# Will this change to a Trainium2 kernel pass its check?

The kernel runs 3 model parts in a row (gemma, jetmoe, whisper) on the 8 cores of one Trainium2 chip. It is written with Tile and Bass and kept as a source tree under src/, which a build step joins into one file. The check builds it, runs it in the instruction-level simulator with the race detector on, and compares the outputs with a reference. The source before the change passes.

## The change

~~~diff
--- a/src/common/exchange.py
+++ b/src/common/exchange.py
@@ -73,15 +73,16 @@
         every = [piece for parity in range(2) for _, pieces in moves(parity) for piece in pieces]
         self._sent(lane, 16, [src for _, src in every])
         self.cc.wait_inc(arrived, 16, acquire=[dst for dst, _ in every])
-    def to_root(self, parts):
+    def to_root(self, parts, everyone=False):
         arrivals = [self._begin(False)[0] for _ in parts]
         for core in arms(self.tc, [POOL]):
             for arrived, (slot, src, landing) in zip(arrivals, parts):
-                if core.rank:
+                if core.rank or everyone:
                     how = dict(dma_engine_mask=core.engines_to(0), **core.target(0))
                     self.cc.remote_dma(slot(core.rank), src, remote_sem=arrived, local_sem=None, **how)
-                else:
-                    self.cc.wait_inc(arrived, increments_to_root(), acquire=landing)
+            for arrived, (slot, src, landing) in zip(arrivals, parts):
+                if not core.rank:
+                    self.cc.wait_inc(arrived, increments_to_root(everyone), acquire=landing)
         self._sent()
     def _settle_oldest(self):
         lane = self.unread[0][0]
--- a/src/common/ring.py
+++ b/src/common/ring.py
@@ -10,9 +10,9 @@
         self.fed, self.freed, self.issued = sems.ring("fed", n), sems.get("freed"), sems.get("issued")
         self.n, self.pieces, self.slots = n, list(pieces), {}
         self.used = {}
-    def feed(self, name, numbers):
+    def feed(self, name, numbers, after=None):
         sync = self.nc.sync
-        with section(self.tc, name) as done:
+        with section(self.tc, name, after) as done:
             done(self.issued, 1, *(self.slots[slot] for slot in sorted({i % self.n for i in numbers})))
             sync.sem_inc(self.issued, 1)
             for i in numbers:
--- a/src/common/topology.py
+++ b/src/common/topology.py
@@ -24,11 +24,11 @@
     for arm in tc.SwitchCoreId(engines, n=ARMS):
         yield Core(arm)
 @cache
-def increments_to_root():
+def increments_to_root(everyone):
     sums = {}
     for i in range(ARMS):
         core = Core(ArmIdentity(i, n=ARMS))
-        if core.rank:
+        if core.rank or everyone:
             chip = (core.arm.node_id_4, core.arm.logical // N_CORES)
             sums[chip] = sums.get(chip, 0) + core.engines_to(0).bit_count()
     (total,) = set(sums.values())
--- a/src/gemma/down.py
+++ b/src/gemma/down.py
@@ -24,7 +24,7 @@
     k.ex_out.scatter_blocks(k.got[t][:], part[:])
 def finish(k, t):
     nc, r, got, pair = k.nc, k.r[t], k.got[t], k.pair
-    combine(nc, got[:, 0:4, :], got[:, 0:4, :], got[:, 4:8, :], ALU.add)
+    k.arrived = combine(nc, got[:, 0:4, :], got[:, 0:4, :], got[:, 4:8, :], ALU.add)
     combine(nc, pair[:], got[:, 0:2, :], got[:, 2:4, :], ALU.add)
     combine(nc, k.y2[:], pair[:, 0, :], pair[:, 1, :], ALU.add)
     nc.vector.tensor_tensor_reduce(
--- a/src/jetmoe/body.py
+++ b/src/jetmoe/body.py
@@ -36,21 +36,23 @@
         "squares:0 transpose:0 gather:0 take:0",
         "squares:1 transpose:1 gather:1 take:1 norms:0:2 preload:silu products:0",
         "activate:0 products:1 activate:1",
-        "squares:2 transpose:2 gather:2 take:2 norms:2:3 products:2 activate:2",
+        "squares:2 transpose:2 gather:2 take:2 norms:2:3 turn:0 turn:1 products:2 activate:2 turn:2",
     )
     play(k, order[step], STAGES)
+    if step == TB - 1:
+        k.hidden = shared_gather_send(k, slice(0, step * P))
 def last_tile(k):
     take_tile(k, TB - 1)
     play(k, f"norms:{TB - 1}:{TB} prepare_scales scales gathered:{ND - 1}:{ND}", STAGES)
+def connect_hidden(k):
+    k.hidden_tiles()
+    k.ex_hidden = open_exchange(k, [k.hs_all], 4, 0, "b", patient=False)
 def connect(k, following):
     k.received_tiles(following)
-    remote = [k.hs_all, k.s_recv, *k.y_recv, k.following]
+    remote = [k.s_recv, *k.y_recv, k.following]
     k.ex = open_exchange(k, remote, SENDS, 7, "a", patient=False)
 def shared_expert(k):
-    order = f"""
-        products:3 turn:0 gathered:0:4 turn:1 load_slots gathered:4:8 turn:2 gathered:8:{BLOCKS_BEFORE}
-    """
-    play(k, order, STAGES)
+    play(k, f"products:3 gathered:0:4 load_slots gathered:4:{BLOCKS_BEFORE}", STAGES)
 def gate_section(k, p):
     nc = k.nc
     with section(k.tc, "gate") as done:
@@ -100,11 +102,11 @@
 def routed_expert(k):
     p = k.p
     gate_section(k, p)
-    hidden = shared_gather_send(k)
+    k.hidden += shared_gather_send(k, slice((TB - 1) * P, TB * P))
     load_window_starts(k)
     up_start_section(k, p)
-    for arrival in hidden:
-        k.ex.arrive(arrival)
+    for arrival in k.hidden:
+        k.ex_hidden.arrive(arrival)
     up_section(k, p)
     k.free("hs_all")
 def overflow_check(k):
--- a/src/jetmoe/combine.py
+++ b/src/jetmoe/combine.py
@@ -24,21 +24,22 @@
         pairs = [(k.weigh[:, u, :], k.y_recv[i][:, u, cols]) for u in range(2)]
         accumulate(k.nc, ob, pairs, start=False, skip_group_check=True)
     for cols, ob, which in sum_places(k, g):
-        take(k.nc, which, k.near[i][0:OWN, 0, cols], ob)
+        take(k.nc, which, k.own[i][:, cols], ob)
 def collect(k):
-    def part(i, near, far):
+    def part(i, own, near, far):
         def slot(rank):
             if rank < IN_SBUF[i]:
                 return near[ts(rank % 2, OWN), rank // 2, :]
             return far[ts(rank - IN_SBUF[i], OWN), :]
-        return slot, near[0:OWN, 0, :], [near[:]] + ([far[:, :]] if far is not None else [])
+        return slot, own[:], [near[:]] + ([far[:, :]] if far is not None else [])
     look_back(k.nc, k.following, on=POOL)
-    k.ex_root.to_root([part(i, *both) for i, both in enumerate(zip(k.near, k.far))])
+    k.ex_root.to_root([part(i, *three) for i, three in enumerate(zip(k.own, k.near, k.far))], everyone=True)
+    k.free("own")
 def hand_on(k, i):
     cols, width = batch_columns(i), k.following.shape[1]
     if cols.start < width:
         n = min(cols.stop, width) - cols.start
-        hand_over(k.ex, k.following, k.near[i][0:OWN:TB, 0, 0:n], slice(cols.start, cols.start + n))
+        hand_over(k.ex, k.following, k.own[i][0:OWN:TB, 0:n], slice(cols.start, cols.start + n))
 def store(k):
     for core in arms(k.tc, [SP]):
         for i, (near, far) in enumerate(zip(k.near, k.far)) if core.rank == 0 else ():
--- a/src/jetmoe/config.py
+++ b/src/jetmoe/config.py
@@ -32,7 +32,7 @@
 SEND_BEHIND = 2 * N_PIECES + COMPLETE[0] + 1
 FSJ = FSL // 16
 DSL = D // N_CORES
-SENDS = 3 + len(BATCHES) + 2
+SENDS = 1 + len(BATCHES) + 2
 def batch_columns(i):
     first, (last, n) = GROUPS[BATCHES[i][0]][0], GROUPS[BATCHES[i][-1]]
     return slice(first * P, (last + n) * P)
--- a/src/jetmoe/layer.py
+++ b/src/jetmoe/layer.py
@@ -25,21 +25,22 @@
         self.squares = []
         self.sg_s = self.small("sg_s", [P, FSL], F32)
         self.hs = [self.tile(region, f"hs{b}", [P, FSL]) for b, region in enumerate(("small", "small", "more"))]
+    def hidden_tiles(self):
+        self.hsT, self.hs_all = self.tile("hsT", "hsT", [P, 2, T]), self.tile("hs_all", "hs_all", [P, FSJ, T])
     def received_tiles(self, following):
         self.free("gates")
         self.following = self.tile("next", "next_x", following)
         tile = self.tile
-        self.hs_all = tile("hs_all", "hs_all", [P, FSJ, T])
         self.s_recv = tile("s_recv", "s_recv", [OWN, D])
         self.y_recv = [tile("y_recv", f"y_recv{i}", [P, 2, batch_width(i)]) for i in range(len(BATCHES))]
-        self.hsT = tile("hsT", "hsT", [P, 2, T])
         self.hs_last = tile("last", "hs_last", [P, FSL])
         self.sg_last = tile("last", "sg_last", [P, FSL], F32)
         self.s_send = tile("s_send", "s_send", [P, TB, DSL])
     def finished_tiles(self):
-        self.near, self.far = [], []
+        self.own, self.near, self.far = [], [], []
         for i, in_sbuf in enumerate(IN_SBUF):
             n, rows = batch_width(i), T - in_sbuf * OWN
+            self.own.append(self.tile("own", f"own{i}", [OWN, n]))
             self.near.append(self.tile("near", f"near{i}", [P, in_sbuf // 2, n]))
             self.far.append(self.nc.dram_tensor(f"far{i}", [rows, n], BF16) if rows else None)
         self.finished = [*self.near, *(far[:, :] for far in self.far if far is not None)]
--- a/src/jetmoe/overflow.py
+++ b/src/jetmoe/overflow.py
@@ -115,8 +115,8 @@
 def replace_rows(k, total):
     for here, there in owned(k, total):
         k.nc.sync.dma_start(out=here, in_=there)
-    for i, near in enumerate(k.near):
-        k.nc.vector.tensor_copy(near[0:OWN, 0, :], k.dense_own[:, batch_columns(i)])
+    for i, own in enumerate(k.own):
+        k.nc.vector.tensor_copy(own[:], k.dense_own[:, batch_columns(i)])
     x = k.tile("dense", "dense_next", k.following.shape, F32)
     k.nc.sync.dma_start(out=x[:], in_=total[0 : x.shape[0], 0 : x.shape[1]])
     k.nc.vector.tensor_copy(k.following[:], x[:])
--- a/src/jetmoe/plan.py
+++ b/src/jetmoe/plan.py
@@ -15,6 +15,7 @@
     s_recv=area("H2", 0, 4096),
     y_recv=area("A B", 0, 8192),
     near=area("E", 0, 8704),
+    own=area("H2", 19520, 4096),
     sg=area("H2", 4736, 14784),
     hid=area("D1", 0, 7392),
     yw=area("D1", 7392, 8192),
--- a/src/jetmoe/shared.py
+++ b/src/jetmoe/shared.py
@@ -22,10 +22,11 @@
     )
     if p is not None:
         mult.then_inc(p.tile3, 1)
-def turned_place(k):
-    return k.bank[6][:].bitcast(BF16)[:, 2 * (STRIDE + 2) : 2 * (STRIDE + 2) + 2 * P]
+def turned_place(k, b):
+    bank, at = (6, 2 * (STRIDE + 2)) if b == TB - 1 else (7, 2 * P * b)
+    return k.bank[bank][:].bitcast(BF16)[:, at : at + 2 * P]
 def shared_turn(k, b, p=None):
-    nc, tb, hs = k.nc, turned_place(k), k.hs[b] if p is None else k.hs_last
+    nc, tb, hs = k.nc, turned_place(k, b), k.hs[b] if p is None else k.hs_last
     if p is not None:
         nc.tensor.wait_ge(p.tile3, 2)
     turn = transpose_all(
@@ -38,14 +39,14 @@
     copy = take(nc, ACT, k.hsT[0:FSB, 1, ts(b, P)], tb[0:FSB, P : 2 * P])
     if p is not None:
         copy.then_inc(p.tile3, 1)
-def shared_gather_send(k):
+def shared_gather_send(k, tokens):
     nj = P // 16
     return [
-        k.ex.everyone(
-            k.hs_all[:, js, :], src, "R (j i) f -> S (R i) j f", sizes={"j": js.stop - js.start}, tracked=False,
+        k.ex_hidden.everyone(
+            k.hs_all[:, js, tokens], src, "R (j i) f -> S (R i) j f", sizes={"j": js.stop - js.start}, tracked=False,
             later=True,
         )
-        for src, js in ((k.hsT[:, 0, :], slice(0, nj)), (k.hsT[0:FSB, 1, :], slice(nj, FSJ)))
+        for src, js in ((k.hsT[:, 0, tokens], slice(0, nj)), (k.hsT[0:FSB, 1, tokens], slice(nj, FSJ)))
     ]
 def shared_down_place(k):
     return k.bank[N_BANKS - 1][:, 512 - DSL : 512]
--- a/src/schedule.py
+++ b/src/schedule.py
@@ -30,9 +30,8 @@
         gemma_body.output(gemma, beside_output(gemma, moe, routing))
         jetmoe_body.last_tile(moe)
         store_rows(gemma, NT - 1)
-        feed(moe, (3, 11))
         gemma.ex_out.settle()
-        gemma.free("late", "rows", "sums", "pair", "got", "parts", "x1_own")
+        gemma.free("late", "rows", "sums", "pair", "parts", "x1_own")
         jetmoe_body.connect(moe, [P, TEXT_WIDTH])
         jetmoe_body.shared_expert(moe)
         moe.free("ws")
@@ -48,9 +47,9 @@
         moe.map.let_go()
         moe.free(*(region for region in moe.map.regions if region not in ("near", "next")))
         whisper_body.token_path(text, lambda: collect(moe), lambda: store_moe(moe))
-def feed(moe, slots, pieces=None):
+def feed(moe, slots, pieces=None, after=None):
     moe.slots(*slots)
-    moe.ring.feed(f"ring{slots[0]}", pieces or slots)
+    moe.ring.feed(f"ring{slots[0]}", pieces or slots, after)
 def beside_units(moe, routing):
     def between(n):
         if n == NT:
@@ -77,6 +76,10 @@
             moe.x_own = gemma.own
             moe.input_tiles()
             gemma.spare = spare_columns(moe)
+        elif t == NT + 1:
+            gemma.free("got")
+            feed(moe, (3, 11), after=gemma.arrived)
+            jetmoe_body.connect_hidden(moe)
         elif t == NT + 2:
             store_rows(gemma, 2)
         if t >= NT - 1:
--- a/src/whisper/loads.py
+++ b/src/whisper/loads.py
@@ -33,7 +33,6 @@
     k.w_cv = [tile("w_cv", f"w_cv{n}", [P, 5, 320]) for n in range(2)]
     k.mem += [tile("memT", "mem3", [P, D])] + [tile("frames_last", f"mem{f}", [P, D]) for f in (4, 5)]
     k.w_oO = tile("frames_last", "w_oO", [P, N_CORES, CW])
-    k.w_cq = tile("w_cq", "w_cq", [P, NK, CW])
     memr = tiles_of(ins["mem"][:, :])
     wck, wcv = runs(ins["w_ck"][:, :]), runs(ins["w_cv"][:, :])
     wo = ins["w_o"][:, :].rearrange("(i r) c -> r i c", r=320)
@@ -47,11 +46,13 @@
     w_o += [load(k.w_oC, mid, k.w_oC[:].rearrange("p q c -> p (q c)"))]
     k.stream.section("ld_whisper", [mem(0), *halves(k.w_ck, wck), mem(1), *qkv])
     k.next_loads = [*w_o, mem(2), mem(3)]
-    k.middle_loads = [[mem(4), load(k.w_cq, runs(ins["w_cq"][:, :])), mem(5)], halves(k.w_cv, wcv)]
+    k.middle_loads = [[mem(4), mem(5)], halves(k.w_cv, wcv)]
 def next_loads(k):
     k.stream.section("ld_whisper2", k.next_loads, after=k.mark["x"], in_flight=lambda i: IN_FLIGHT)
 def late_weights(k):
     ins = k.ins
+    k.w_cq = k.tile("w_cq", "w_cq", [P, NK, CW])
+    k.middle_loads[0].insert(1, load(k.w_cq, runs(ins["w_cq"][:, :])))
     k.w_coO = k.tile("w_out", "w_coO", [P, N_CORES, CW])
     k.w_coC = k.tile("w_out", "w_coC", [64, 4, CW])
     wco = ins["w_co"][:, :].rearrange("(i r) c -> r i c", r=320)
~~~

## Review

The diff places own at H2 offset 19520 in src/jetmoe/plan.py, moves hsT and hs_all to an earlier creation, and frees got before ring slots 3 and 11 are fed. Which areas hold these names, and which other regions share their bytes?

~~~text
$ cat -n src/jetmoe/plan.py | sed -n '1,80p'
1	from src.common.arena import SLOT, area
2	from src.common.hw import ACT, DVE
3	REGIONS = dict(
4	    gates=area("A", 4416, 160),
5	    small=area("H1", 0, 2 * SLOT),
6	    ws=area("D2", 4608, 11264),
7	    hT=area("D0", 4768 + SLOT, 5376),
8	    last=area("C", 2 * SLOT, 1056),
9	    more=area("H2", 4096, 640),
10	    xT=area("D1", 0, 16384),
11	    hsT=area("D1", 16384, 2048),
12	    s_send=area("D2", 2 * SLOT, 2048),
13	    hs_all=area("F", 0, 11264),
14	    next=area("F", 11264, 2560),
15	    s_recv=area("H2", 0, 4096),
16	    y_recv=area("A B", 0, 8192),
17	    near=area("E", 0, 8704),
18	    sg=area("H2", 4736, 14784),
19	    hid=area("D1", 0, 7392),
20	    yw=area("D1", 7392, 8192),
21	    y_send=area("F G", 13920, 8192),
22	    slot0=area("H1", 2 * SLOT, SLOT),
23	    slot1=area("C", 0, SLOT),
24	    slot2=area("C", SLOT, SLOT),
25	    slot3=area("D0", 4768, SLOT),
26	    slot4=area("D3", 0, SLOT),
27	    slot5=area("D3", SLOT, SLOT),
28	    slot6=area("H0", 0, SLOT),
29	    slot7=area("H0", SLOT, SLOT),
30	    slot8=area("H0", 2 * SLOT, SLOT),
31	    slot9=area("D2", 0, SLOT),
32	    slot10=area("D2", SLOT, SLOT),
33	    slot11=area("E", 0, SLOT),
34	    dense=area("C"),
35	    dense_w=area("H1", 2 * SLOT, SLOT),
36	)
37	BANKS = dict(route=6, weigh=7)
38	DOWN_BANKS = ((0, 3), (3, 3), (6, 3), (9, 3), (12, 2), (14, 2))
39	CUT_BANKS = ({DVE: 0, ACT: 1}, {DVE: 2, ACT: 3}, {DVE: 4}, {ACT: 5})
40	TURN_BANKS = ((6, 7), (6, 7), (0, 1), (4, 5))
41	SUM_BANKS = ({DVE: 2, ACT: 3}, {DVE: 6, ACT: 7}, {DVE: 0}, {ACT: 1})
~~~

The plan, printed before the change, shows hs_all in area F from 0, hsT in D1 from 16384, and slot3 and slot11 in D0 and E; the diff adds own in H2 from 19520. Which regions of the other kernels lie in D0, D1, E, F and H2, how long are the areas, and what is SLOT?

~~~text
$ grep -rnE 'area\(|^SLOT|AREAS|SLOT =|SIZES|BANKS? ?=' src
src/jetmoe/config.py:18:PER_BANK = 3
src/jetmoe/plan.py:4:    gates=area("A", 4416, 160),
src/jetmoe/plan.py:5:    small=area("H1", 0, 2 * SLOT),
src/jetmoe/plan.py:6:    ws=area("D2", 4608, 11264),
src/jetmoe/plan.py:7:    hT=area("D0", 4768 + SLOT, 5376),
src/jetmoe/plan.py:8:    last=area("C", 2 * SLOT, 1056),
src/jetmoe/plan.py:9:    more=area("H2", 4096, 640),
src/jetmoe/plan.py:10:    xT=area("D1", 0, 16384),
src/jetmoe/plan.py:11:    hsT=area("D1", 16384, 2048),
src/jetmoe/plan.py:12:    s_send=area("D2", 2 * SLOT, 2048),
src/jetmoe/plan.py:13:    hs_all=area("F", 0, 11264),
src/jetmoe/plan.py:14:    next=area("F", 11264, 2560),
src/jetmoe/plan.py:15:    s_recv=area("H2", 0, 4096),
src/jetmoe/plan.py:16:    y_recv=area("A B", 0, 8192),
src/jetmoe/plan.py:17:    near=area("E", 0, 8704),
src/jetmoe/plan.py:18:    sg=area("H2", 4736, 14784),
src/jetmoe/plan.py:19:    hid=area("D1", 0, 7392),
src/jetmoe/plan.py:20:    yw=area("D1", 7392, 8192),
src/jetmoe/plan.py:21:    y_send=area("F G", 13920, 8192),
src/jetmoe/plan.py:22:    slot0=area("H1", 2 * SLOT, SLOT),
src/jetmoe/plan.py:23:    slot1=area("C", 0, SLOT),
src/jetmoe/plan.py:24:    slot2=area("C", SLOT, SLOT),
src/jetmoe/plan.py:25:    slot3=area("D0", 4768, SLOT),
src/jetmoe/plan.py:26:    slot4=area("D3", 0, SLOT),
src/jetmoe/plan.py:27:    slot5=area("D3", SLOT, SLOT),
src/jetmoe/plan.py:28:    slot6=area("H0", 0, SLOT),
src/jetmoe/plan.py:29:    slot7=area("H0", SLOT, SLOT),
src/jetmoe/plan.py:30:    slot8=area("H0", 2 * SLOT, SLOT),
src/jetmoe/plan.py:31:    slot9=area("D2", 0, SLOT),
src/jetmoe/plan.py:32:    slot10=area("D2", SLOT, SLOT),
src/jetmoe/plan.py:33:    slot11=area("E", 0, SLOT),
src/jetmoe/plan.py:34:    dense=area("C"),
src/jetmoe/plan.py:35:    dense_w=area("H1", 2 * SLOT, SLOT),
src/jetmoe/plan.py:37:BANKS = dict(route=6, weigh=7)
src/jetmoe/plan.py:38:DOWN_BANKS = ((0, 3), (3, 3), (6, 3), (9, 3), (12, 2), (14, 2))
src/jetmoe/plan.py:39:CUT_BANKS = ({DVE: 0, ACT: 1}, {DVE: 2, ACT: 3}, {DVE: 4}, {ACT: 5})
src/jetmoe/plan.py:40:TURN_BANKS = ((6, 7), (6, 7), (0, 1), (4, 5))
src/jetmoe/plan.py:41:SUM_BANKS = ({DVE: 2, ACT: 3}, {DVE: 6, ACT: 7}, {DVE: 0}, {ACT: 1})
src/whisper/plan.py:3:    frames=area("D3"),
src/whisper/plan.py:4:    memT=area("H0"),
(89 lines in all)
~~~

The result stopped at 40 of 89 lines before the Gemma plan and did not show SLOT or the area lengths. Src/jetmoe/plan.py imports SLOT from src/common/arena.py; which regions of all kernels lie in C, D0, D1, E, F and H2, and how is an area sized?

~~~text
$ grep -rnE '^ +[A-Za-z0-9_]+=area\("([A-Z0-9]+ )*(C|D0|D1|E|F|H2)( [A-Z0-9]+)*"|^SLOT|^ *\(?"?(H2|D0|D1|E|F)"?[=:,]|^def area' src
src/jetmoe/plan.py:7:    hT=area("D0", 4768 + SLOT, 5376),
src/jetmoe/plan.py:8:    last=area("C", 2 * SLOT, 1056),
src/jetmoe/plan.py:9:    more=area("H2", 4096, 640),
src/jetmoe/plan.py:10:    xT=area("D1", 0, 16384),
src/jetmoe/plan.py:11:    hsT=area("D1", 16384, 2048),
src/jetmoe/plan.py:13:    hs_all=area("F", 0, 11264),
src/jetmoe/plan.py:14:    next=area("F", 11264, 2560),
src/jetmoe/plan.py:15:    s_recv=area("H2", 0, 4096),
src/jetmoe/plan.py:17:    near=area("E", 0, 8704),
src/jetmoe/plan.py:18:    sg=area("H2", 4736, 14784),
src/jetmoe/plan.py:19:    hid=area("D1", 0, 7392),
src/jetmoe/plan.py:20:    yw=area("D1", 7392, 8192),
src/jetmoe/plan.py:21:    y_send=area("F G", 13920, 8192),
src/jetmoe/plan.py:23:    slot1=area("C", 0, SLOT),
src/jetmoe/plan.py:24:    slot2=area("C", SLOT, SLOT),
src/jetmoe/plan.py:25:    slot3=area("D0", 4768, SLOT),
src/jetmoe/plan.py:33:    slot11=area("E", 0, SLOT),
src/jetmoe/plan.py:34:    dense=area("C"),
src/whisper/plan.py:6:    frames_last=area("D0", 4768, SLOT),
src/whisper/plan.py:8:    vectors=area("F", 0, 11264),
src/whisper/plan.py:9:    w_cq=area("H2", 19520, 3200),
src/whisper/plan.py:11:    w_down=area("C", 0, 12800),
src/whisper/plan.py:12:    probs=area("D1"),
src/whisper/plan.py:13:    far=area("F G", 13920, 13728),
src/whisper/plan.py:15:    tokens=area("H2", 0, 19520),
src/whisper/plan.py:16:    x1=area("C", 12800, 5184),
src/whisper/plan.py:17:    x2=area("D0", 4768 + SLOT, 5472),
src/gemma/plan.py:5:    mid=area("C"),
src/gemma/plan.py:6:    x=area("D0"),
src/gemma/plan.py:7:    xT=area("D1"),
src/gemma/plan.py:10:    wo=area("E"),
src/gemma/plan.py:11:    h2=area("F"),
src/gemma/plan.py:15:    w2=area("H2"),
src/gemma/plan.py:16:    w_down=area("D0 D1 D2", 0, 41472),
src/gemma/plan.py:18:    hid=area("E"),
src/gemma/plan.py:19:    sums=area("C", 2 * SLOT, 1152),
src/gemma/plan.py:20:    pair=area("H2", 0, 2304),
src/gemma/plan.py:21:    got=area("F"),
src/gemma/plan.py:23:    own=area("D0", 0, 4608),
src/gemma/plan.py:24:    next=area("H2", 4736, 18432),
(48 lines in all)
~~~

Whisper's w_cq covers H2 from 19520 for 3200 bytes, the first 3200 of the 4096 bytes of the new own; Gemma's got is area F, where hs_all goes; Gemma's w_down lies in D0 D1 D2 from 0 for 41472 bytes, where slot3 and hsT go. In which order does src/schedule.py free and allocate these?

~~~text
$ cat -n src/schedule.py | sed -n '1,80p'
1	from src.common.hw import P, POOL
2	from src.common.order import run
3	from src.gemma import body as gemma_body
4	from src.gemma.config import NT
5	from src.gemma.down import keep_own, store as store_rows
6	from src.gemma.layer import Gemma
7	from src.jetmoe import body as jetmoe_body
8	from src.jetmoe.combine import collect, store as store_moe
9	from src.jetmoe.config import D as MOE_WIDTH, TB
10	from src.jetmoe.dispatch import spare_columns
11	from src.jetmoe.layer import Jetmoe
12	from src.jetmoe.loads import load_gates, load_shared, load_shared_down
13	from src.jetmoe.route import route
14	from src.whisper import body as whisper_body
15	from src.whisper.config import D as TEXT_WIDTH, T as TEXT_TOKENS
16	from src.whisper.layer import Whisper
17	def schedule(program):
18	    with program.tc.manual_schedule():
19	        gemma = Gemma(program, program.outs[0])
20	        gemma_body.prologue(gemma)
21	        gemma_body.attention(gemma)
22	        moe = Jetmoe(program, program.outs[1], gemma.own_rows)
23	        gemma_body.projection_and_norm(gemma)
24	        gemma_body.first_units(gemma)
25	        load_gates(moe)
26	        load_shared(moe)
27	        feed(moe, range(4, 9))
28	        routing = route(moe)
29	        gemma_body.other_units(gemma, beside_units(moe, routing))
30	        gemma_body.output(gemma, beside_output(gemma, moe, routing))
31	        jetmoe_body.last_tile(moe)
32	        store_rows(gemma, NT - 1)
33	        feed(moe, (3, 11))
34	        gemma.ex_out.settle()
35	        gemma.free("late", "rows", "sums", "pair", "got", "parts", "x1_own")
36	        jetmoe_body.connect(moe, [P, TEXT_WIDTH])
37	        jetmoe_body.shared_expert(moe)
38	        moe.free("ws")
39	        feed(moe, (9, 10), [i for i in range(9, len(moe.ring.pieces)) if i != 11])
40	        gemma.free("next")
41	        moe.routed_tiles()
42	        keep_own(gemma)
43	    jetmoe_body.routed_expert(moe)
44	    text = Whisper(program, program.outs[2], moe.following[0:TEXT_TOKENS, :])
45	    with program.tc.manual_schedule():
46	        jetmoe_body.down_and_sums(moe, lambda: whisper_body.first_stages(text))
47	        gemma.map.close()
48	        moe.map.let_go()
49	        moe.free(*(region for region in moe.map.regions if region not in ("near", "next")))
50	        whisper_body.token_path(text, lambda: collect(moe), lambda: store_moe(moe))
51	def feed(moe, slots, pieces=None):
52	    moe.slots(*slots)
53	    moe.ring.feed(f"ring{slots[0]}", pieces or slots)
54	def beside_units(moe, routing):
55	    def between(n):
56	        if n == NT:
57	            moe.program.rank(POOL)
58	        elif n == 2 * NT:
59	            feed(moe, (0,))
60	            load_shared_down(moe)
61	        elif n > 2 * NT:
62	            run(routing, 1)
63	    return between
64	def beside_output(gemma, moe, routing):
65	    def between(t):
66	        if t == 0:
67	            feed(moe, (1, 2))
68	            run(routing, 1)
69	        elif t == 1:
70	            run(routing)
71	        elif t == 2:
72	            store_rows(gemma, 0)
73	        elif t == NT - 1:
74	            store_rows(gemma, 1)
75	            gemma.own_tile()
76	            moe.x = [tile[:, 0:MOE_WIDTH] for tile in gemma.next]
77	            moe.x_own = gemma.own
78	            moe.input_tiles()
79	            gemma.spare = spare_columns(moe)
80	        elif t == NT + 2:
~~~

The schedule frees got at line 35 after the settle at line 34; the change frees it at t == NT + 1 inside between. Called from gemma_body.output, between(t) must be placed against down.finish. Where are got, parts, ex_out, NT, between and w_down used in src/gemma?

~~~text
$ grep -rnE 'got|ex_out|^NT|beside|between\(|free\(|def |w_down|x1_own|spare|bank' src/gemma/down.py
10:def send_x1(k):
11:    k.ex_out.scatter_rows(k.x1_own[:], k.x1[:])
12:def make_gain(k):
14:def down(k, t, beside):
17:        k.ex_out.release(part)
20:        accumulate(k.nc, y[:], [(k.hid[t, n // 3][:, n % 3, :], k.w_down[n][:, lo:hi]) for n in range(FC // P)])
22:        for end in beside.get(c, ()):
24:    k.ex_out.scatter_blocks(k.got[t][:], part[:])
25:def finish(k, t):
26:    nc, r, got, pair = k.nc, k.r[t], k.got[t], k.pair
27:    combine(nc, got[:, 0:4, :], got[:, 0:4, :], got[:, 4:8, :], ALU.add)
28:    combine(nc, pair[:], got[:, 0:2, :], got[:, 2:4, :], ALU.add)
36:    if k.spare is None:
39:        ps, how = k.spare[:, t : t + 1], dict(start=False, skip_group_check=True)
43:    scaled_sum(nc, k.rows_out[t][:], k.y2[:], r[:, 5:6], k.x1_own[:, t, :])
44:    hand_over_blocks(k.ex_out, k.next[t][:], k.rows_out[t][:])
46:def store(k, t):
50:def keep_own(k):
~~~

The got tile of the diff is written by scatter_blocks in src/gemma/down.py and read in finish. The body of src/gemma/body.py holds the output loop; at which stage relative to down.finish does between(NT + 1) run, and which banks and regions are then live?

~~~text
$ cat -n src/gemma/body.py | sed -n '50,129p'
50	    k.steps = steps = tokens(k, q=project_q, a=attend, o=output_projection)
51	    for u in range(2):
52	        steps |= {f"k{u}": project_k(k, u), f"v{u}": project_v(k, u), f"rot{u}": rotary_tables(k, u)}
53	    order = """
54	        k0* v0* xx:2 xx:3 stats:2 stats:3 rot0 k1* rot0* rotate:0 scale:1 v1* rot1
55	        q0* rot1* q1 a0 q1* a0 q2 a1 a0* rotate:1 q2* a1 q3 q3 gains a1* a2 q3* o0 a2 a3 o0* a2*
56	    """
57	    play(k, order, STAGES, steps)
58	def projection_and_norm(k):
59	    order = """
60	        share:0:y a3 o1 a3* o1* load_up share:1:y warm:4:6 residual:0 o2 input:0 share:0:x o2* residual:1 o3 share:2:y
61	        input:1 share:1:x o3*
62	    """
63	    play(k, order, STAGES, k.steps)
64	def first_units(k):
65	    k.hidden_tiles()
66	    steps = tokens(k, s=mlp_scale) | {f"u{t}": gate_up(k, 0, t, t) for t in range(NT)}
67	    order = """
68	        u0 share:3:y residual:2 u0 input:2 share:2:x residual:3 u0 s0 input:3 share:3:x load_second u1 s0* u0* u1 s1 u1
69	        s1* u1* u2 u2 u2 s2
70	    """
71	    play(k, order, STAGES, steps)
72	    load_gate_up(k, 2, None)
73	    load_down(k)
74	    load_owned_gain(k)
75	    play(k, "u3 s2* u2* u3 s3 u3 s3* u3*", STAGES, steps)
76	    k.ex.settle()
77	    k.free("w0", "mix")
78	def other_units(k, between):
79	    for n in range(NT, 3 * NT):
80	        g, t = divmod(n, NT)
81	        gate_up_pipeline(k, g, t, n)
82	        if n == 2 * NT - 1:
83	            k.free("w1")
84	        between(n)
85	def output(k, between):
86	    k.output_tiles()
87	    make_gain(k)
88	    k.ex_out = open_exchange(k, [k.x1_own, *k.got, *k.next], 2 * NT + 1, 4, "c")
89	    send_x1(k)
90	    ends = [finish(k, t) for t in range(NT)]
91	    for t in range(NT):
92	        down(k, t, {1: ends[t - 2 : t - 1], 2: ends[t - 1 : t]} if t else {})
93	        between(t)
94	    run(ends[NT - 2])
95	    between(NT)
96	    run(ends[NT - 1], 1)
97	    between(NT + 1)
98	    run(ends[NT - 1])
99	    between(NT + 2)
~~~

Output runs one step of ends[NT - 1] before between(NT + 1) and the rest after, with line numbers 96 to 98. Which operations of down.finish precede the yield there, does the reader of got lie before it, and what is k.spare used for at lines 36 to 40?

~~~text
$ cat -n src/gemma/down.py | sed -n '1,56p'
1	from src.common.exchange import hand_over_blocks
2	from src.common.hw import ACT, ALU, DVE, P, SP, ts
3	from src.common.norms import power
4	from src.common.order import run
5	from src.common.products import accumulate, combine, product, scaled_sum, take
6	from src.common.topology import arms
7	from src.common.vectors import one_plus
8	from src.gemma.config import CHUNKS, COLS, D, EPS, FC, NT, OWN
9	TAKES = (DVE, ACT, DVE, ACT, ACT)
10	def send_x1(k):
11	    k.ex_out.scatter_rows(k.x1_own[:], k.x1[:])
12	def make_gain(k):
13	    k.g_m2 = one_plus(k, "late", "g_m2", k.g_m2_raw[:], [P, COLS])
14	def down(k, t, beside):
15	    part = k.parts[t % 2]
16	    if t >= 2:
17	        k.ex_out.release(part)
18	    for c, (lo, hi) in enumerate(CHUNKS):
19	        y = k.psum("y2", [P, hi - lo], turn=len(CHUNKS) * t + c)
20	        accumulate(k.nc, y[:], [(k.hid[t, n // 3][:, n % 3, :], k.w_down[n][:, lo:hi]) for n in range(FC // P)])
21	        take(k.nc, TAKES[c], part[:, lo:hi], y[:])
22	        for end in beside.get(c, ()):
23	            run(end, 1)
24	    k.ex_out.scatter_blocks(k.got[t][:], part[:])
25	def finish(k, t):
26	    nc, r, got, pair = k.nc, k.r[t], k.got[t], k.pair
27	    combine(nc, got[:, 0:4, :], got[:, 0:4, :], got[:, 4:8, :], ALU.add)
28	    combine(nc, pair[:], got[:, 0:2, :], got[:, 2:4, :], ALU.add)
29	    combine(nc, k.y2[:], pair[:, 0, :], pair[:, 1, :], ALU.add)
30	    nc.vector.tensor_tensor_reduce(
31	        out=k.rows_out[t][:], in0=k.y2[:], in1=k.y2[:], scale=1.0 / D, scalar=0.0, op0=ALU.mult, op1=ALU.add,
32	        accum_out=r[:, 8:9],
33	    )
34	    combine(nc, k.y2[:], k.y2[:], k.g_m2[:], ALU.mult)
35	    yield
36	    if k.spare is None:
37	        ps, how = k.psum("sum_y2", [P, 1])[:], {}
38	    else:
39	        ps, how = k.spare[:, t : t + 1], dict(start=False, skip_group_check=True)
40	    product(nc, ps, k.same[:].rearrange("p c i -> p (c i)"), r[:, 8:9], **how)
41	    nc.vector.tensor_scalar_add(r[:, 4:5], ps, EPS)
42	    power(nc, r[:, 5:6], r[:, 4:5], k.c.minus_half[:])
43	    scaled_sum(nc, k.rows_out[t][:], k.y2[:], r[:, 5:6], k.x1_own[:, t, :])
44	    hand_over_blocks(k.ex_out, k.next[t][:], k.rows_out[t][:])
45	    k.stream.store((k.own_rows[ts(t, P), :], k.rows_out[t][:]))
46	def store(k, t):
47	    for core in arms(k.tc, [SP]):
48	        if core.rank == 0:
49	            k.stream.store((k.out[ts(t, P), :], k.next[t][:]))
50	def keep_own(k):
51	    k.nc.vector.memset(k.own[:], 0.0)
52	    for t in range(NT):
53	        rows = k.own[32 * t : 32 * t + OWN, :].rearrange("i (c f) -> i c f", f=COLS)
54	        k.stream.store((rows, k.own_rows[ts(t, P), :].rearrange("(c i) f -> i c f", i=OWN)))
~~~

Got is last read at line 28, before the yield at line 35, so it is freed after the reads are issued; k.spare holds PSUM columns, of which finish writes column t with start=False at lines 39 and 40. Src/schedule.py line 79 takes it from spare_columns in src/jetmoe/dispatch.py. In which bank and columns does it lie, against the new bank 7 turns?

~~~text
$ cat -n src/jetmoe/dispatch.py | sed -n '1,75p'
1	from src.common.hw import ACT, ALU, BF16, DVE, F32, P, ts
2	from src.common.norms import power, square_sum
3	from src.common.products import accumulate, take, take_blocks, transpose_all
4	from src.common.ring import Sums, spans
5	from src.common.sync import no_wait
6	from src.common.vectors import feature_blocks, split_high_low
7	from src.jetmoe.config import CAP, D, EPS, ND, PER_BANK, STRIDE, TB
8	def sum_squares(k, b):
9	    junk = k.hT[:].rearrange("p j s -> p (j s)")[:, 0:D]
10	    k.squares.append(square_sum(k.nc, k.x[b], k.ssq[:, b : b + 1], junk))
11	def norm_scales(k, first, end):
12	    tiles = slice(first, end)
13	    k.nc.vector.tensor_scalar(
14	        out=k.ssq[:, tiles], in0=k.ssq[:, tiles], scalar1=1.0 / D, scalar2=EPS, op0=ALU.mult, op1=ALU.add
15	    )
16	    power(k.nc, k.rstd[:, tiles], k.ssq[:, tiles], k.c.minus_half[:].to_broadcast([P, end - first]))
17	def half_bank(k, h):
18	    return k.bank[(0, 7)[h]][:].bitcast(BF16).rearrange("p (j t) -> p j t", j=ND // 2)
19	def transpose_tile(k, b):
20	    x = feature_blocks(k.x[b], ND)
21	    transpose_all(k.nc, k.c.ident[:], [(half_bank(k, j // 8)[:, j % 8, :], x[:, j, :]) for j in range(ND)])
22	def evacuate_tile(k, b, *act):
23	    for h in range(2):
24	        js, which = ts(h, ND // 2), ACT if h in act else DVE
25	        take_blocks(k.nc, which, k.xT[:, js, ts(b, P)], half_bank(k, h), k.gT[:, js], wide=which == DVE)
26	def gathered(k):
27	    return Sums(k.bank[1:], spans(ND + 2, PER_BANK), CAP, STRIDE)
28	def spare_columns(k):
29	    return gathered(k)[ND + 1]
30	def gather_tile(k, b):
31	    sums, x = gathered(k), feature_blocks(k.x[b], ND)
32	    for j in range(ND):
33	        k.nc.tensor.matmul(
34	            sums[j], x[:, j, :], k.pick[:, b, :],
35	            start=b == 0 and sums.opens(j), stop=b == TB - 1, skip_group_check=True,
36	        )
37	def slot_scales_prepare(k):
38	    terms = [k.small(name, [P, TB]) for name in ("rs_hi", "rs_lo")]
39	    split_high_low(k.nc, [term[:] for term in terms], k.rstd[:])
40	    k.rs_wide = k.small("rs_wide", [P, 2, TB, P])
41	    for n, term in enumerate(terms):
42	        take(k.nc, DVE, k.rs_wide[:, n], term[:].rearrange("p (b o) -> p b o", o=1).to_broadcast([P, TB, P]))
43	def slot_scales(k):
44	    out = gathered(k)[ND + 1]
45	    accumulate(k.nc, out, [(k.rs_wide[:, n // TB, n % TB, :], k.pick[:, n % TB, :]) for n in range(2 * TB)])
46	    k.slot_rstd = k.small("slot_rstd", [P, CAP], F32)
47	    take(k.nc, DVE, k.slot_rstd[:], out)
48	def evacuate_gathered(k, js, signal=None):
49	    for j in js:
50	        done = k.nc.vector.scalar_tensor_tensor(
51	            k.hT[:, j, :], gathered(k)[j], k.gT[:, j : j + 1], k.slot_rstd[:], ALU.mult, ALU.mult
52	        )
53	        if signal is not None:
54	            done.then_inc(signal, 1)
55	            continue
56	        for square in k.squares:
57	            no_wait(k.tc, done, square, "the slots' scales come from the squares already")
~~~

With three sums per bank from bank 1, spare is entry ND + 1; its bank follows ND, unread, and half_bank uses banks 0 and 7. Bank 7 thus carries transpose:2's transposes before the new turns. In src/jetmoe/shared.py, of the diff, which banks do products, activate and turn use, and what else shares bank 7?

~~~text
$ cat -n src/jetmoe/shared.py | sed -n '1,75p'
1	from src.common.hw import ACT, AF, ALU, BF16, N_BANKS, N_CORES, P, ts
2	from src.common.products import accumulate, take, transpose_all
3	from src.jetmoe.config import DSL, FSA, FSB, FSJ, FSL, ND, STRIDE, TB
4	def shared_bank(k, b):
5	    return k.bank[(0, 7)[b % 2]]
6	def shared_products(k, b):
7	    out = shared_bank(k, b)[:, 0 : 2 * FSL].rearrange("p (n f) -> p n f", n=2)
8	    accumulate(k.nc, out, [(k.xT[:, j, ts(b, P)], k.ws[:, :, j, :]) for j in range(ND)])
9	def shared_activate(k, b, p=None):
10	    nc, bank = k.nc, shared_bank(k, b)
11	    rs = k.rstd[:, b : b + 1]
12	    def by_block(ap):
13	        return ap.rearrange("p (i j) -> p j i", j=FSJ)
14	    sg, hs = (k.sg_s, k.hs[b]) if p is None else (k.sg_last, k.hs_last)
15	    act = nc.scalar.activation(sg[:], bank[:, 0:FSL], AF.Silu, scale=rs)
16	    if p is not None:
17	        act.then_inc(p.tile3, 1)
18	        nc.vector.wait_ge(p.tile3, 1)
19	    mult = nc.vector.scalar_tensor_tensor(
20	        hs[:].rearrange("p (j i) -> p j i", j=FSJ), by_block(bank[:, FSL : 2 * FSL]), rs, by_block(sg[:]),
21	        ALU.mult, ALU.mult,
22	    )
23	    if p is not None:
24	        mult.then_inc(p.tile3, 1)
25	def turned_place(k):
26	    return k.bank[6][:].bitcast(BF16)[:, 2 * (STRIDE + 2) : 2 * (STRIDE + 2) + 2 * P]
27	def shared_turn(k, b, p=None):
28	    nc, tb, hs = k.nc, turned_place(k), k.hs[b] if p is None else k.hs_last
29	    if p is not None:
30	        nc.tensor.wait_ge(p.tile3, 2)
31	    turn = transpose_all(
32	        nc, k.c.ident[:], [(tb[:, 0:P], hs[:, 0:FSA]), (tb[0:FSB, P : 2 * P], hs[:, FSA:FSL])]
33	    )
34	    if p is not None:
35	        turn.then_inc(p.tile3, 1)
36	        nc.scalar.wait_ge(p.tile3, 3)
37	    take(nc, ACT, k.hsT[:, 0, ts(b, P)], tb[:, 0:P])
38	    copy = take(nc, ACT, k.hsT[0:FSB, 1, ts(b, P)], tb[0:FSB, P : 2 * P])
39	    if p is not None:
40	        copy.then_inc(p.tile3, 1)
41	def shared_gather_send(k):
42	    nj = P // 16
43	    return [
44	        k.ex.everyone(
45	            k.hs_all[:, js, :], src, "R (j i) f -> S (R i) j f", sizes={"j": js.stop - js.start}, tracked=False,
46	            later=True,
47	        )
48	        for src, js in ((k.hsT[:, 0, :], slice(0, nj)), (k.hsT[0:FSB, 1, :], slice(nj, FSJ)))
49	    ]
50	def shared_down_place(k):
51	    return k.bank[N_BANKS - 1][:, 512 - DSL : 512]
52	def shared_down_products(k, p, b):
53	    for j in range(FSJ):
54	        mm = k.nc.tensor.matmul(
55	            shared_down_place(k), k.hs_all[:, j, ts(b, P)], k.wsd[:, j, :],
56	            start=False, stop=j == FSJ - 1, skip_group_check=True,
57	        )
58	        p(mm, *[p.summed] * (j == FSJ - 1))
59	def take_shared_rows(k, p):
60	    nc = k.nc
61	    for b in range(TB):
62	        nc.scalar.wait_ge(p.summed, b + 1)
63	        copy = take(nc, ACT, k.s_send[:, b, :], shared_down_place(k))
64	        if b < TB - 1:
65	            copy.then_inc(p.taken, 1)
66	            nc.scalar.wait_ge(p.taken, b + 1)
67	            copy = nc.scalar.activation(shared_down_place(k), k.c.zero_columns(DSL), AF.Copy)
68	        copy.then_inc(p.sent, 1)
69	def shared_rows_exchange(k):
70	    rows = k.s_recv[:].rearrange("m (r f) -> m r f", r=N_CORES)
71	    k.ex.everyone(rows, k.s_send[:], rearrange="R (S i) b f -> S (i b) R f", tracked=False)
~~~

Bank 7 turns fill float columns 0 to 383, products use banks 0 and 7, and shared_down_place adds in bank 7 with start=False; line 67 zeroes it after tiles 0 to 2 are taken, but how it starts for tile 0 was not shown. The heaviest matter is lanes and sends in src/common/exchange.py of the diff: what does _sent() record when to_root passes no source, and how are lanes and the hidden sends counted and released?

~~~text
$ cat -n src/common/exchange.py | sed -n '14,93p'
14	        self.tc, self.block, self.patient = tc, block, patient
15	        self.cc = block.__enter__()
16	        slots = list(self.cc.sems)[spare:]
17	        self.arrivals, self.lanes = slots[:sends], slots[sends:]
18	        self.unread = []
19	    def _begin(self, tracked):
20	        lane = None
21	        if tracked:
22	            lane = self.lanes.pop(0)
23	            self.lanes.append(lane)
24	            while self.patient and any(u[0] is lane for u in self.unread):
25	                self._settle_oldest()
26	        return self.arrivals.pop(0), lane
27	    def _sent(self, lane=None, count=0, srcs=()):
28	        if lane is not None:
29	            self.unread.append((lane, count, list(srcs)))
30	        if self.block is not None:
31	            self.block.__exit__(None, None, None)
32	            self.block = None
33	    def meet(self, *outs):
34	        self.cc.wait_entry_barrier(synchronizes=[o[:] for o in outs])
35	        self._sent()
36	    def everyone(self, dst, src, repeat=None, tracked=True, later=False, **pattern):
37	        arrived, lane = self._begin(tracked)
38	        if repeat is not None:
39	            pattern["repeat"] = repeat
40	        inc = self.cc.remote_dma_broadcast_einops(dst, src, remote_sem=arrived, local_sem=lane, **pattern)
41	        self._sent(lane, self.tc.nc.gpsimd.remote_dma_broadcast_local_sem_inc, [src])
42	        if later:
43	            return arrived, inc, dst
44	        self.arrive((arrived, inc, dst))
45	    def gather(self, dst, src):
46	        self.everyone(dst, src, _pattern("R p -> S p R", src))
47	    def gather_rows(self, dst, src):
48	        self.everyone(dst, src, _pattern("R p -> S (R p)", src))
49	    def gather_in_turn(self, dst, src):
50	        self.everyone(dst, src, _pattern("R i -> S (i R)", src))
51	    def scatter(self, dst, src, **how):
52	        return self.everyone(dst, src, rearrange=_pattern("R (S i) -> S i R", src), **how)
53	    def scatter_rows(self, dst, src, **how):
54	        sizes = dict(i=src.shape[0] // N_CORES)
55	        return self.everyone(dst, src, rearrange=_pattern("R (S i) -> S (R i)", src), sizes=sizes, **how)
56	    def scatter_blocks(self, dst, src, **how):
57	        i, blocks = src.shape[0] // N_CORES, src.rearrange("p (c f) -> p c f", c=N_CORES)
58	        return self.everyone(dst, blocks, rearrange="R (S i) c f -> S (c i) R f", sizes=dict(i=i), **how)
59	    def arrive(self, arrival):
60	        slot, inc, dst = arrival
61	        self.cc.wait_inc(slot, inc, acquire=[dst])
62	    def pair(self, moves):
63	        arrived, lane = self._begin(True)
64	        share = 16 // len(moves(0))
65	        for core in arms(self.tc, [POOL]):
66	            self.cc.remote_dma_fused(
67	                [
68	                    core.transfer(core.rank ^ flip, range(n * share, (n + 1) * share), pieces, arrived)
69	                    for n, (flip, pieces) in enumerate(moves(core.rank % 2))
70	                ],
71	                local_sem=lane,
72	            )
73	        every = [piece for parity in range(2) for _, pieces in moves(parity) for piece in pieces]
74	        self._sent(lane, 16, [src for _, src in every])
75	        self.cc.wait_inc(arrived, 16, acquire=[dst for dst, _ in every])
76	    def to_root(self, parts):
77	        arrivals = [self._begin(False)[0] for _ in parts]
78	        for core in arms(self.tc, [POOL]):
79	            for arrived, (slot, src, landing) in zip(arrivals, parts):
80	                if core.rank:
81	                    how = dict(dma_engine_mask=core.engines_to(0), **core.target(0))
82	                    self.cc.remote_dma(slot(core.rank), src, remote_sem=arrived, local_sem=None, **how)
83	                else:
84	                    self.cc.wait_inc(arrived, increments_to_root(), acquire=landing)
85	        self._sent()
86	    def _settle_oldest(self):
87	        lane = self.unread[0][0]
88	        mine = [u for u in self.unread if u[0] is lane]
89	        self.unread = [u for u in self.unread if u[0] is not lane]
90	        srcs = [src for u in mine for src in u[2]]
91	        self.cc.wait_inc(lane, sum(u[1] for u in mine), acquire_for_writing=srcs, block_collective=True)
92	    def release(self, tile):
93	        while any(src.tensor.name == tile[:].tensor.name for u in self.unread for src in u[2]):
~~~

Lines 76 to 85 show that to_root sends with local_sem=None and _sent() records nothing; they name no wait on the source of a send, so what orders own before w_cq was not shown. Schedule line 49 also frees regions. Where are map.regions, let_go, finished_tiles, late_weights, collect, and every open_exchange and increments_to_root?

~~~text
$ grep -rnE 'open_exchange\(|late_weights|middle_loads|next_loads\(|finished_tiles|ex_root|collect\b|\.regions|let_go|def free|increments_to_root|def token_path|fence\(|memset_bank|shared_down_place\(' src
src/jetmoe/body.py:48:    k.ex = open_exchange(k, remote, SENDS, 7, "a", patient=False)
src/jetmoe/body.py:117:    k.finished_tiles()
src/jetmoe/body.py:121:    k.ex_root = open_exchange(k, k.finished, len(BATCHES), 0, "c")
src/jetmoe/body.py:129:    k.ex_root.meet(*k.finished)
src/jetmoe/layer.py:39:    def finished_tiles(self):
src/jetmoe/shared.py:50:def shared_down_place(k):
src/jetmoe/shared.py:55:            shared_down_place(k), k.hs_all[:, j, ts(b, P)], k.wsd[:, j, :],
src/jetmoe/shared.py:63:        copy = take(nc, ACT, k.s_send[:, b, :], shared_down_place(k))
src/jetmoe/shared.py:67:            copy = nc.scalar.activation(shared_down_place(k), k.c.zero_columns(DSL), AF.Copy)
src/jetmoe/combine.py:28:def collect(k):
src/jetmoe/combine.py:36:    k.ex_root.to_root([part(i, *both) for i, both in enumerate(zip(k.near, k.far))])
src/whisper/body.py:14:from src.whisper.loads import first_loads, first_vectors, late_weights, next_loads, small_loads
src/whisper/body.py:31:    k.stream.behind(k.middle_loads[n], k.bg.last)
src/whisper/body.py:50:    k.ex = open_exchange(k, received, SENDS, 1, "b", patient=False)
src/whisper/body.py:57:    next_loads(k)
src/whisper/body.py:121:def token_path(k, collect, store):
src/whisper/body.py:125:    collect()
src/whisper/body.py:127:    k.late = late_weights(k)
src/whisper/loads.py:50:    k.middle_loads = [[mem(4), load(k.w_cq, runs(ins["w_cq"][:, :])), mem(5)], halves(k.w_cv, wcv)]
src/whisper/loads.py:51:def next_loads(k):
src/whisper/loads.py:53:def late_weights(k):
src/schedule.py:8:from src.jetmoe.combine import collect, store as store_moe
src/schedule.py:48:        moe.map.let_go()
src/schedule.py:49:        moe.free(*(region for region in moe.map.regions if region not in ("near", "next")))
src/schedule.py:50:        whisper_body.token_path(text, lambda: collect(moe), lambda: store_moe(moe))
src/gemma/body.py:36:    k.ex = open_exchange(k, received, 24, 6, "a")
src/gemma/body.py:88:    k.ex_out = open_exchange(k, [k.x1_own, *k.got, *k.next], 2 * NT + 1, 4, "c")
src/common/arena.py:52:        self.arena, self.layer, self.regions, self.banks = arena, layer, regions, dict(banks)
src/common/arena.py:55:        (base, size), at = self.regions[region], self.used[region]
src/common/arena.py:60:    def free(self, *regions):
src/common/arena.py:65:        self.free(*self.regions)
src/common/arena.py:66:        self.let_go()
src/common/arena.py:71:    def let_go(self, *banks):
src/common/exchange.py:3:from src.common.topology import arms, increments_to_root
src/common/exchange.py:5:def open_exchange(k, outs, sends, lanes, stream, patient=True):
src/common/exchange.py:84:                    self.cc.wait_inc(arrived, increments_to_root(), acquire=landing)
src/common/program.py:27:    def free(self, *regions):
src/common/topology.py:27:def increments_to_root():
~~~

Schedule line 49 frees each region but near and next; own is not excepted, so it appears freed before collect at line 50 sends it. In src/common/arena.py line 65 close frees self.regions, likely the plan's list. What do the libraries do with a tile used after its release?

~~~text
$ grep -rnE '(after|been|already|was|is|not) (it )?(been |was )?(releas|freed)|(releas|freed).{0,50}(Error|assert|raise|access|use)|(Error|assert|raise).{0,60}(releas|freed)|use.after' lib/concourse
(library or docs, not printed)
~~~

The search printed no library error for a tile used after its release; the body of free in src/common/arena.py stayed unread. Own against schedule line 49, and own's sends against w_cq, remain open. Does the changed kernel pass with both open?

## Verdict

1. The change sends three tiles' hidden rows early, puts their turns in bank 7, and sends root rows from own, whose first 3200 bytes w_cq later covers.
2. Banks: gather_tile (dispatch.py 30-36) still accumulates, and finish writes spare with start=False (down.py 39-40). Turns 0 to 2 leave bank 6 for bank 7. There they follow take:2, and products:2 uses bank 0 (shared.py 5). Tile 3 keeps bank 6, as before. Closed for the order; how shared_down_place starts for tile 0 was not read.
3. Got: the last reader (down.py 28) precedes the yield at line 35, so free("got") at NT + 1 follows the reads. Closed for program order; the release itself was not read.
4. Counts: two sends leave "a" (the first term of SENDS goes from 3 to 1) and four go to "b". The wait and the sends share everyone, so the awaited count sums over the same cores that send. Reuse of "b" at whisper/body.py 50 stays open, likely safe because routed_expert awaits all four.
5. Own: to_root passes local_sem=None (exchange.py 82). late_weights follows collect (whisper/body.py 125-127), but w_cq's load waits in middle_loads. Open, likely ordered by a later exchange.
6. The weightiest: schedule.py 49 excepts only near and next, so own appears freed before collect. The body of free in src/common/arena.py was not read. Open; a release that waits for its accessors likely tolerates it.

Forecast: passes.

## The check

~~~text
tile_stack_gemma_jetmoe_whisper_b.py: 50 modules, 3162 lines
Relative error of output 0 in the simulator: 8.000e-03
Relative error of output 1 in the simulator: 9.049e-03
Relative error of output 2 in the simulator: 1.021e-02
1 passed
~~~

## What the pass rests on

The check passed with output errors of 8.000e-03, 9.049e-03 and 1.021e-02, so the open points did not fire. Turns 0 to 2 now precede gather:3, whose sums stay open in PSUM. In src/common, how does transpose_all set start, and when does Sums.opens let a block start a bank?

~~~text
$ grep -rnE 'def transpose_all|transpose\(|start=|stop=|def opens|def spans|is_first|return .*(first|per_bank|%)|class Sums|skip_group_check' src/common
src/common/products.py:3:def accumulate(nc, out, pairs, start=True, stop=True, **how):
src/common/products.py:6:        last = nc.tensor.matmul(out, lhsT, rhs, start=start and n == 0, stop=stop and n == len(pairs) - 1, **how)
src/common/products.py:10:def transpose_all(nc, ident, moves):
src/common/products.py:12:        last = nc.tensor.transpose(dst, src, ident)
src/common/products.py:54:        k.nc.tensor.matmul(out, k.c.zeros[:, 0:P], k.c.zero_columns(2 * ZEROS), start=True, stop=True)
src/common/arena.py:29:    return sum(AREAS[name] for name in order[:first]) + at, size
src/common/ring.py:30:        return self.slots[i % self.n]
src/common/ring.py:38:class Sums:
src/common/ring.py:42:        return next((b, n - first) for b, (first, count) in enumerate(self.spans) if first <= n < first + count)
src/common/ring.py:43:    def opens(self, n):
src/common/ring.py:54:def spans(count, per_bank):
src/common/ring.py:55:    return [(first, min(per_bank, count - first)) for first in range(0, count, per_bank)]
src/common/ring.py:65:        return self.ring.piece(self.first + n)
~~~

Line 12 of src/common/products.py calls nc.tensor.transpose without a start flag; opens is named at ring.py line 43 with its rule unshown, and spans gives three blocks per bank. What do the library and simulator do with the accumulate flags of a PSUM bank at the start of a matmul or transpose?

~~~text
$ grep -rnE 'has_written|zero_region|pending_zero|pending.zero|accumulat(e|ion) (flag|bit|group)|start_flag|start_tensor_calc|is_transpose.*start|clears? .*bank' lib/concourse
(library or docs, not printed)
~~~

The search pointed to lib/concourse/kernels/einsum.py line 600, which says that a start clears written bits, not data, for the whole two-kilobyte bank. Whether the chip pages confirm this, and whether transposes count as starts, was not shown. What do the docs say on the start flag and transposes in PSUM?

~~~text
$ grep -rnE 'start=|start flag|written bit|whole bank|entire bank|2 ?KB|2 ?KiB|transpose.*(start|PSUM|bank)' docs
(library or docs, not printed)
~~~

Docs page engines/06-advanced-details.md line 154 and memories/02-psum.md lines 13 and 14 say a start clears written bits for the whole bank, within the 32-partition quadrants that the matmul writes; 01-tensor-engine.md line 439 makes transpose a matmul, with its start unshown. In src/jetmoe/body.py, does gather:3 follow the early turns, and which tile's columns does it fill?

~~~text
$ cat -n src/jetmoe/body.py | sed -n '14,58p'
14	from src.jetmoe.down import copy_rows, cut_windows, down_pieces, turn_windows
15	from src.jetmoe.overflow import recompute_dense
16	from src.jetmoe.route import load_slots_in_use, load_window_starts
17	from src.jetmoe.routed import (
18	    Projection, activate_gate, gate_projection, multiply_up, up_projection_rest, up_projection_start,
19	)
20	from src.jetmoe.shared import (
21	    shared_activate, shared_gather_send, shared_products, shared_rows_exchange, shared_turn, take_shared_rows,
22	)
23	def preload(k, function):
24	    k.nc.scalar.preload_act_table(dict(silu=AF.Silu)[function])
25	def gathered_blocks(k, first, end):
26	    evacuate_gathered(k, range(first, end))
27	STAGES = dict(
28	    preload=preload, squares=sum_squares, transpose=transpose_tile, gather=gather_tile, take=evacuate_tile,
29	    norms=norm_scales, prepare_scales=slot_scales_prepare, scales=slot_scales, gathered=gathered_blocks,
30	    products=shared_products, activate=shared_activate, turn=shared_turn, load_slots=load_slots_in_use,
31	)
32	def take_tile(k, b):
33	    play(k, f"squares:{b} transpose:{b} gather:{b} take:{b}{':1' * (b == TB - 1)}", STAGES)
34	def early_tiles(k, step):
35	    order = (
36	        "squares:0 transpose:0 gather:0 take:0",
37	        "squares:1 transpose:1 gather:1 take:1 norms:0:2 preload:silu products:0",
38	        "activate:0 products:1 activate:1",
39	        "squares:2 transpose:2 gather:2 take:2 norms:2:3 turn:0 turn:1 products:2 activate:2 turn:2",
40	    )
41	    play(k, order[step], STAGES)
42	    if step == TB - 1:
43	        k.hidden = shared_gather_send(k, slice(0, step * P))
44	def last_tile(k):
45	    take_tile(k, TB - 1)
46	    play(k, f"norms:{TB - 1}:{TB} prepare_scales scales gathered:{ND - 1}:{ND}", STAGES)
47	def connect_hidden(k):
48	    k.hidden_tiles()
49	    k.ex_hidden = open_exchange(k, [k.hs_all], 4, 0, "b", patient=False)
50	def connect(k, following):
51	    k.received_tiles(following)
52	    remote = [k.s_recv, *k.y_recv, k.following]
53	    k.ex = open_exchange(k, remote, SENDS, 7, "a", patient=False)
54	def shared_expert(k):
55	    play(k, f"products:3 gathered:0:4 load_slots gathered:4:{BLOCKS_BEFORE}", STAGES)
56	def gate_section(k, p):
57	    nc = k.nc
58	    with section(k.tc, "gate") as done:
~~~

Line 45 runs gather:3 through take_tile after the turns of line 39, and each gather matmul starts a bank at b == 0 at most, so a cleared bank would lose tiles 0 to 2. Which values of D, ND, PER_BANK, STRIDE, CAP and TB decide which feature blocks lie in bank 6?

~~~text
$ grep -rnE '^(D|ND|T|TB|CAP|STRIDE|PER_BANK|BLOCKS_BEFORE|.*\bD\b.*|.*\bSTRIDE\b.*|.*\bND\b.*) ?=|^.*(ND|TB|STRIDE|CAP)\b.* = ' src/jetmoe/config.py
2:T = 512
3:TB = T // P
4:D = 2048
5:ND = D // P
15:CAP = 168
17:STRIDE = 170
18:PER_BANK = 3
25:BLOCKS_BEFORE = 11
32:SEND_BEHIND = 2 * N_PIECES + COMPLETE[0] + 1
~~~

ND is 16 (2048 / 128) and PER_BANK 3, so block 15 opens the sixth group, k.bank[6], with blocks 16 and 17. Bank 6 is open from gather:0 to gather:3, while turns 0 to 2 now come between. Does the check fail when those turns go back to bank 6, columns untouched by the sums?

Bank 7 for turns 0 to 2 keeps PE transposes out of bank 6 while block 15 of the gathered sums is still accumulating there. Line 39 of src/jetmoe/body.py now places those turns before gather:3. In bank 6 they would touch float columns 172 to 299, apart from block 15 at 0 to 167, but a transpose that likely counts as a start clears the whole bank's written bits. Gather:3, with start=False, would then overwrite block 15 and lose tiles 0 to 2. No access loses its order, so the fault should show as wrong values.

~~~diff
--- a/src/jetmoe/shared.py
+++ b/src/jetmoe/shared.py
@@ -23,7 +23,7 @@
     if p is not None:
         mult.then_inc(p.tile3, 1)
 def turned_place(k, b):
-    bank, at = (6, 2 * (STRIDE + 2)) if b == TB - 1 else (7, 2 * P * b)
+    bank, at = 6, 2 * (STRIDE + 2)
     return k.bank[bank][:].bitcast(BF16)[:, at : at + 2 * P]
 def shared_turn(k, b, p=None):
     nc, tb, hs = k.nc, turned_place(k, b), k.hs[b] if p is None else k.hs_last
~~~

The build succeeds and no race is reported. Output 1 misses the reference because block 15 loses tiles 0 to 2; output 2, which likely takes following from it, probably misses too, while output 0 stays near 8.0e-03.

~~~text
tile_stack_gemma_jetmoe_whisper_b.py: 50 modules, 3162 lines
Relative error of output 0 in the simulator: 8.000e-03
Relative error of output 1 in the simulator: 7.321e-02
Relative error of output 2 in the simulator: 9.621e-02
E   AssertionError: relative error 7.321042e-02 > 2e-2 in output 1
E   assert 0.07321042216498563 < 0.02
1 failed
~~~

## Why

Line 39 of src/jetmoe/body.py runs turns 0 to 2 before gather:3, while block 15 of the gathered sums still accumulates in bank 6; turned_place in src/jetmoe/shared.py puts them, as BF16, in bank 7. By memories/02-psum.md (measured on trn2), a tensor-engine transpose of one- or two-byte elements, whatever its start flag, clears its bank's written bits in the quadrants written, and a start=False matmul overwrites where they are clear. With these turns in bank 6, output 1's error rose from 9.049e-03 to 7.321e-02, which bears this out, though no printed line shows the bits or block 15.

In these runs the check held with turns 0 to 2 outside bank 6 between gather:0 and gather:3 and failed with them inside it, in columns apart from block 15; the earlier source ran them after gather:3.

Read before the verdict: src/jetmoe/plan.py:1-80, src/schedule.py:1-80, src/gemma/body.py:50-129, src/gemma/down.py:1-56, src/jetmoe/dispatch.py:1-75, src/jetmoe/shared.py:1-75, src/common/exchange.py:14-93.
